# Will this change to a Trainium2 kernel pass its check?

The kernel runs 3 model parts in a row (llama1b, internvit, internlm) on the 8 cores of one Trainium2 chip. It is written with Tile and Bass and kept as a source tree under src/, which a build step joins into one file. The check builds it, runs it in the instruction-level simulator with the race detector on, and compares the outputs with a reference. The source before the change passes.

## The change

~~~diff
--- a/src/common/consts.py
+++ b/src/common/consts.py
@@ -18,7 +18,8 @@
     e.at["mask"] = pool.mark(nc.gpsimd.tensor_copy(out=a.mask[:], in_=low))
 def fixed(e):
     nc, a, dve = e.nc, e.arena, e.dve
-    for place, value in ((a.xnE[:], 0.0), (a.pick[:], 0.0), (a.kT[64:128], 0.0), (a.qT[64:128], 0.0), (a.z[:], 0.0), (a.v[:, :, :, 64:65], 1.0), (a.vecrows[:], 0.0)):
+    e.at["xnE clear"] = dve.mark(nc.vector.memset(a.xnE[:], 0.0))
+    for place, value in ((a.pick[:], 0.0), (a.kT[64:128], 0.0), (a.qT[64:128], 0.0), (a.z[:], 0.0), (a.v[:, :, :, 64:65], 1.0), (a.vecrows[:], 0.0)):
         dve.mark(nc.vector.memset(place, value))
     dve.wait(dve.last())
     e.at["fixed"] = dve.mark(nc.vector.memset(a.kT[64:65], 1.0))
--- a/src/common/exchange.py
+++ b/src/common/exchange.py
@@ -1,23 +1,23 @@
 from src.common.names import ALL
 class Exchange:
     def __init__(self, e):
-        self.e, self.first, self.sent = e, True, []
+        self.e, self.sent = e, []
     def send(self, name, out, src, tensors, after, repeat=None, rearrange=None, **sizes):
         e = self.e
         got, sent = e.gate("got_" + name, tensors[:1]), e.gate("sent_" + name, tensors[1:])
         e.pool.wait(*after, *self.sent[:-3])
-        extra = dict(bir_kernel_barrier=ALL) if self.first else {}
-        self.first = False
         kind = dict(repeat=repeat) if repeat else dict(rearrange=rearrange)
-        e.nc.gpsimd.remote_dma_broadcast_einops(out, src, remote_sem=got.sem, local_sem=sent.sem, sizes=sizes or None, **kind, **extra)
+        e.nc.gpsimd.remote_dma_broadcast_einops(out, src, remote_sem=got.sem, local_sem=sent.sem, sizes=sizes or None, **kind)
         e.at[name, "got"] = got.raise_by(16)
         e.at[name, "sent"] = sent.raise_by(e.nc.gpsimd.remote_dma_broadcast_local_sem_inc)
         self.sent.append(e.at[name, "sent"])
-    def credit(self, name, buffers, after):
+    def hello(self):
+        self.credit("hello", [], [], bir_kernel_barrier=ALL)
+    def credit(self, name, buffers, after, **how):
         e = self.e
         gate, said = e.gate("credit_" + name, []), e.gate("said_" + name, [])
         e.pool.wait(*after)
-        word = e.nc.gpsimd.remote_sem_update_broadcast(gate.sem, said.sem, replica_group_size=8, release=buffers)
+        word = e.nc.gpsimd.remote_sem_update_broadcast(gate.sem, said.sem, replica_group_size=8, release=buffers, **how)
         e.at[name] = gate.raise_by(word.ins.remote_sem_inc())
         e.at[name, "sent"] = said.raise_by(word.ins.local_sem_inc())
 
--- a/src/common/places.py
+++ b/src/common/places.py
@@ -5,7 +5,7 @@
 TOP = SLOT * SLOTS
 LATE = (TOP + 96448, TOP + 104640)
 PLAN = {
-    "hE": (SLOT * NOW, [128, 8, 768], BF),
+    "hE": (SLOT * NOW, [128, 4, 8, 256], BF),
     "ident": (TOP, [128, 128], BF),
     "mask": (TOP + 256, [128, 128], BF),
     "pick": (TOP + 512, [128, 208], BF),
@@ -39,7 +39,7 @@
     "pT": (TOP + 37408, [128, 2, 6, 4, 128], BF),
     "xE": (TOP + 49696, [128, 2048], BF),
     "xnE": (TOP + 53792, [128, 2048], BF),
-    "hsE": (TOP + 57888, [128, 48, 16], BF),
+    "hsE": (TOP + 57888, [128, 64, 16], BF),
     "part": (TOP + 49696, [128, 3, 2048], BF),
     "recvA": (TOP + 61984, [128, 3, 2048], BF),
     "recvB": (TOP + 74272, [128, 3, 2048], BF),
--- a/src/llama/attention.py
+++ b/src/llama/attention.py
@@ -23,7 +23,7 @@
 def output(e, t):
     a = e.arena
     part = a.part[:, t % 3, :]
-    mix.output(e, C, t, view(e.stream.tensor("w_o"), [2, 2048]), part, [e.stream.mark["w_o"]], [e.at[f"o{t - 3}" if t > 2 else "hE", "sent"]])
+    mix.output(e, C, t, view(e.stream.tensor("w_o"), [2, 2048]), part, [e.stream.mark["w_o"]], [e.at[f"o{t - 3}" if t > 2 else "hE5", "sent"]])
     if t == C.tiles - 1:
         e.stream.release("w_o", e.at["1part", t, "pe"])
     if t < 3:
--- a/src/llama/config.py
+++ b/src/llama/config.py
@@ -1,5 +1,5 @@
 from src.common.config import Attention
 TILES, WIDTH = 6, 2048
-DIRECT = 3
+DIRECT = 2
 ATTENTION = Attention("1", 4, TILES, True, 3 * ("adaa",) + 3 * ("aaaa",), q="qT", k="kT", v="v", p="pT", mix="mix", mixT="mixT", small="small", reads=512, inv=16)
 
--- a/src/llama/early.py
+++ b/src/llama/early.py
@@ -2,32 +2,34 @@
 from src.common.names import AF, CORES, OP
 from src.common.norm import inv_rms, over_rms
 from src.common.turn import columns
-from src.llama.config import DIRECT, WIDTH
-ROWS = slice(0, 48)
+from src.llama.config import DIRECT, TILES, WIDTH
+ROWS = slice(0, 16 * (TILES - DIRECT))
 def load(e):
     g, a = e.nc.gpsimd, e.arena
     gate = e.gate("early", [a.xE])
+    x = e.ins["llama1b_x"][128 * DIRECT :, :].rearrange("(s c j) f -> c s j f", c=CORES, j=16)
     for arm in g.switch_core_id(n=512):
-        first = 128 * DIRECT + 48 * (arm.logical % CORES)
-        g.dma_start(out=a.xE[ROWS, :], in_=e.ins["llama1b_x"][first : first + 48, :]).then_inc(gate.sem, 16)
+        g.dma_start(out=a.xE[ROWS, :], in_=x[arm.logical % CORES]).then_inc(gate.sem, 16)
     e.at["early"] = gate.raise_by(16)
 def norm(e, _=0):
     nc, a, act = e.nc, e.arena, e.act
     ss, rs = a.small[ROWS, 46:47], a.small[ROWS, 47:48]
-    act.wait(e.at["early"], e.at["fixed"])
+    act.wait(e.at["early"], e.at["xnE clear"])
     squared = act.mark(nc.scalar.activation(out=a.xnE[ROWS, :], in_=a.xE[ROWS, :], func=AF.Square, scale=WIDTH**-0.5, accum_out=ss))
     e.at["normedE"] = over_rms(e, a.xE, a.xnE, rs, ROWS, 0, inv_rms(e, rs, ss, squared, ROWS))
 def spread(e, _=0):
     nc, a, dve, g = e.nc, e.arena, e.dve, vectors.gain(e, "llama1b_g_a")
     dve.wait(e.at["llama1b_g_a"])
+    n = ROWS.stop
     def evacuate(b, k0, turned):
         dve.wait(turned)
         src = b.b[:].rearrange("p (k j) -> p j k", k=8)[:, ROWS, :]
-        gain = g[:, k0 : k0 + 8].unsqueeze(1).broadcast_to([128, 48, 8])
+        gain = g[:, k0 : k0 + 8].unsqueeze(1).broadcast_to([128, n, 8])
         return dve.mark(nc.vector.tensor_tensor(out=a.hsE[:, :, k0 : k0 + 8], in0=src, in1=gain, op=OP.mult))
     last = columns(e, a.xnE, slice(0, 128), 16, e.at["normedE"], evacuate)
-    e.exchange.send("hE", a.hE[:], a.hsE[:].rearrange("p j k -> p (j k)"), [a.hE, a.hsE], [last], repeat="R p f -> S p R f")
+    for s in range(TILES - DIRECT):
+        src = a.hsE[:, 16 * s : 16 * s + 16, :].rearrange("p j k -> p (j k)")
+        e.exchange.send(f"hE{DIRECT + s}", a.hE[:, s], src, [a.hE, a.hsE], [last], repeat="R p f -> S p R f")
 def turned(e, t, k):
-    first = 128 * (t - DIRECT)
-    return e.arena.hE[:].rearrange("p r (j k) -> p (r j) k", k=16)[:, first : first + 128, k]
+    return e.arena.hE[:, t - DIRECT].rearrange("p r (j k) -> p (r j) k", k=16)[:, :, k]
 
--- a/src/llama/front.py
+++ b/src/llama/front.py
@@ -34,7 +34,7 @@
 def tokens(e, t, k):
     if t < DIRECT:
         return e.arena.xT[:, t % 2, k, :], e.at["xT", t, k // 8]
-    return early.turned(e, t, k), e.at["hE", "got"]
+    return early.turned(e, t, k), e.at[f"hE{t}", "got"]
 def queries(e, t, part=slice(0, 16)):
     pe, wq = e.pe, view(e.stream.tensor("w_q"), [16, 256])
     if part.start == 0:
--- a/src/llama/middle.py
+++ b/src/llama/middle.py
@@ -3,14 +3,14 @@
 from src.common.names import AF, AXIS, OP
 from src.common.norm import EPS, inv_rms, over_rms
 from src.common.turn import scaled, turn
-from src.llama.config import WIDTH
+from src.llama.config import DIRECT, WIDTH
 def own(e, half):
     return e.arena.own1 if half else e.arena.own0
 def load(e, pid, half):
     nc, dst = e.nc, own(e, half)
     gate = e.gate(f"own{half}", [dst])
     if half:
-        e.sp.wait(e.at["qkv", 2])
+        e.sp.wait(e.at["qkv", DIRECT - 1])
     for c in range(2):
         for s in range(4):
             r, t = 64 * c + 16 * s, 3 * half + min(s, 2)
--- a/src/llama/plan.py
+++ b/src/llama/plan.py
@@ -1,5 +1,5 @@
 from src.common.stream import blocks, features, view
-FIRST = 5
+FIRST = 4
 def loads(ins):
     w = lambda name: ins["llama1b_w_" + name]
     x = lambda t: (("x", t), lambda s: [(s[:, 0:2048], ins["llama1b_x"][128 * t : 128 * t + 128, :])])
@@ -8,7 +8,6 @@
         ("w_q", lambda s: [(view(s, [16, 256])[:, 8 * i : 8 * i + 8], features(w("q")[:, :], 16)[:, 8 * i : 8 * i + 8]) for i in range(2)]),
         x(1),
         ("w_kv", lambda s: [(view(s, [16, 64], 1024 * i), features(w(c)[:, :], 16)) for i, c in enumerate("kv")]),
-        x(2),
         ("w_o", lambda s: [(view(s, [2, 2048]), blocks(w("o")[:, :]))]),
     ]
     for c, j in (("gate", 0), ("gate", 2), ("up", 0), ("up", 2), ("gate", 4), ("up", 4), ("gate", 6), ("up", 6)):
--- a/src/orders.py
+++ b/src/orders.py
@@ -1,5 +1,5 @@
 ATTENTION1 = """
-    F0 N0 w5 y0 w2 P0 f0 z0 F1 k0 R0 f1 Q1 h0 H0 F2 R1 f2 S0 h1 Q2 D0 H1 R2 M0 S1 D1 T0 t0 Q3 h2 H2 M1 V0 R3 S2 X0 h3 D2 T1 t1 Q4 M2
+    F0 N0 w5 P0 y0 f0 z0 w2 F1 k0 R0 f1 Q1 h0 H0 R1 S0 h1 Q2 D0 H1 R2 M0 S1 D1 T0 t0 Q3 h2 H2 M1 V0 R3 S2 X0 h3 D2 T1 t1 Q4 M2
     V1 H3 R4 W0 X1 T2 t2 h4 W1 V2 S3 X2 H4 D3 W2 S4 D4 q5 M3 k5 R5 T3 t3 h5 A0 H5 M4 C0 V3 E0 T4 B0 t4 X3 S5 D5 V4 W3 M5 X4 T5 t5
     W4 V5 a0 X5 c0 W5 b0 d0 p0 G1"""
 HIDDEN = "g2 g3 u2 p2 u3 p3 A1 C1 E1 g4 B1 g5 u4 p4 u5 p5 g6 g7 u6 p6 u7 p7 I0 I1 I2 I3 I4 s0 I5 s1 I6 s2 s3 I7"
--- a/src/schedule.py
+++ b/src/schedule.py
@@ -13,9 +13,10 @@
     vectors.load_gains(e, ["llama1b_g_a"], e.nc.scalar)
     rotary.load(e, 0, 3, e.nc.scalar)
     early.load(e)
-    warm.start(e, 12)
+    warm.start(e, 9)
     e.nc.scalar.preload_act_table_set(steps.EXP)
     consts.fill(e)
+    e.exchange.hello()
     consts.fixed(e)
     e.sp.wait(e.at["queued"])
     e.stream.want(*loads[1 : plan.FIRST])
@@ -29,7 +30,7 @@
     e.y = rank0.buffers(nc, BF)
     queues = {mybir.EngineType.SP, mybir.EngineType.Activation}
     with tc.manual_schedule(engines=queues):
-        with section(e, "main", ["load31", "load32", "load33", *in_flight("r0", "r2")]):
+        with section(e, "main", ["load30", "load31", "load32", *in_flight("r0", "r2")]):
             held = start(e)
             pid = nc.sync.partition_id()
             steps.run_early(e, orders.ATTENTION1 + " " + orders.HIDDEN, pid, held)
--- a/src/steps.py
+++ b/src/steps.py
@@ -37,11 +37,11 @@
 def after_early(e, step, pid, held):
     if step == "k0":
         consts.picker(e)
-    elif step == "F2":
+    elif step == "Q1":
         rotary.load(e, 3, 6, e.nc.sync)
         vectors.load_biases(e)
         vectors.load_gains(e, [n for n in vectors.GAINS if n != "llama1b_g_a"], e.nc.sync)
-        more(e, held, 1, e.at["hE", "got"])
+        more(e, held, 1, e.at["hE5", "got"])
         middle.load(e, pid, 0)
         more(e, held, 2)
     elif step == "Q2":
~~~

## Review

The diff moves tile 2 of the llama layer from the direct path to the early exchange path, changes the hE layout and widens hsE from 48 to 64 rows. The first question is which placements in src/common/places.py now overlap: where hE and hsE end and what lies next to them.

~~~text
$ cat -n src/common/places.py | sed -n '1,80p'
1	from math import prod
2	from src.common.names import BF, F32
3	SLOT, SLOTS = 8192, 12
4	NOW = 10
5	TOP = SLOT * SLOTS
6	LATE = (TOP + 96448, TOP + 104640)
7	PLAN = {
8	    "hE": (SLOT * NOW, [128, 8, 768], BF),
9	    "ident": (TOP, [128, 128], BF),
10	    "mask": (TOP + 256, [128, 128], BF),
11	    "pick": (TOP + 512, [128, 208], BF),
12	    "cols": (TOP + 928, [128, 8], F32),
13	    "gains": (TOP + 960, [128, 80], BF),
14	    "z": (TOP + 1312, [128, 2, 4, 65], BF),
15	    "small": (TOP + 2368, [128, 48], F32),
16	    "eps": (TOP + 2560, [128, 1], F32),
17	    "small2": (TOP + 112832, [128, 64], F32),
18	    "biased": (TOP + 113088, [128, 128], BF),
19	    "bias49": (TOP + 113344, [128, 32], BF),
20	    "half": (TOP + 113408, [128, 1], F32),
21	    "x1": (TOP + 2592, [128, 2048], F32),
22	    "own0": (TOP + 10784, [128, 2048], BF),
23	    "own1": (TOP + 86560, [128, 2048], BF),
24	    "y0": (TOP + 10784, [128, 2048], BF),
25	    "xn": (TOP + 14880, [128, 1024], BF),
26	    "junk": (TOP + 14880, [128, 2048], BF),
27	    "xn2": (TOP + 14880, [128, 1024], BF),
28	    "brow": (TOP + 16928, [33, 1024], BF),
29	    "hs": (TOP + 18976, [128, 2, 16, 48], BF),
30	    "vecrows": (TOP + 18976, [128, 128], BF),
31	    "hs2a": (TOP + 18976, [128, 8, 32], BF),
32	    "hs2b": (TOP + 19488, [128, 8, 48], BF),
33	    "hs3a": (TOP + 20256, [128, 8, 16], BF),
34	    "hs3b": (TOP + 20512, [128, 8, 64], BF),
35	    "hs4": (TOP + 21536, [128, 8, 16], BF),
36	    "blank": (TOP + 22048, [128, 512], BF),
37	    "hTA": (TOP + 22048, [128, 8, 768], BF),
38	    "silu": (TOP + 34336, [128, 2, 384], F32),
39	    "pT": (TOP + 37408, [128, 2, 6, 4, 128], BF),
40	    "xE": (TOP + 49696, [128, 2048], BF),
41	    "xnE": (TOP + 53792, [128, 2048], BF),
42	    "hsE": (TOP + 57888, [128, 48, 16], BF),
43	    "part": (TOP + 49696, [128, 3, 2048], BF),
44	    "recvA": (TOP + 61984, [128, 3, 2048], BF),
45	    "recvB": (TOP + 74272, [128, 3, 2048], BF),
46	    "xT": (TOP + 86560, [128, 2, 16, 128], BF),
47	    "qkT": (TOP + 94752, [128, 5, 768], BF),
48	    "v": (TOP + 102432, [128, 6, 1, 65], BF),
49	    "qk": (TOP + 103232, [128, 2, 5, 64], F32),
50	    "rot_a": (TOP + 105792, [128, 5, 64], F32),
51	    "rot_b": (TOP + 107072, [128, 5, 64], F32),
52	    "turned": (TOP + 108352, [128, 2, 5, 64], BF),
53	    "trig": (TOP + 109632, [128, 3, 6, 32], BF),
54	    "mix": (TOP + 110784, [128, 2, 4, 64], BF),
55	    "mixT": (TOP + 111808, [128, 2, 2, 128], BF),
56	    "hTB": (TOP + 37408, [128, 8, 768], BF),
57	    "hid": (TOP + 49696, [128, 8, 768], BF),
58	    "partL": (TOP + 61984, [128, 5, 1024], BF),
59	    "recvL": (TOP + 72224, [128, 5, 1024], BF),
60	    "recvR": (TOP + 22048, [128, 7, 1024], BF),
61	    "flat": (TOP + 91680, [128, 1024], BF),
62	    "h2Ta": (TOP + 36384, [128, 8, 256], BF),
63	    "h2Tb": (TOP + 40480, [128, 8, 384], BF),
64	    "v2": (TOP + 46624, [128, 5, 2, 65], BF),
65	    "v2T": (TOP + 47936, [128, 640], BF),
66	    "mix2": (TOP + 47936, [128, 2, 2, 64], BF),
67	    "mix2T": (TOP + 48448, [128, 2, 1, 128], BF),
68	    "q2T": (TOP + 82464, [128, 2, 640], BF),
69	    "k2T": (TOP + 85024, [128, 2, 640], BF),
70	    "p2T": (TOP + 66080, [128, 2, 5, 2, 128], BF),
71	    "part2": (TOP + 36384, [128, 5, 1024], BF),
72	    "recv2": (TOP + 72224, [128, 5, 1024], BF),
73	    "wo2": (TOP + 87584, [128, 1024], BF),
74	    "partR": (TOP + 89632, [128, 2, 1024], BF),
75	    "x1b": (TOP + 87584, [128, 1024], F32),
76	    "h3Ta": (TOP + 93728, [128, 8, 128], BF),
77	    "h3Tb": (TOP + 36384, [128, 8, 512], BF),
78	    "hid2": (TOP + 82464, [128, 4, 640], BF),
79	    "recvM": (TOP + 46624, [128, 1, 1024], BF),
80	    "partM": (TOP + 61984, [128, 5, 1024], BF),
~~~

The placements show hE ends at 81920 + 4*8*256*2 = 98304, which is TOP, and hsE ends at TOP + 57888 + 2048 = TOP + 59936, inside part[2] (TOP + 57888 to TOP + 61984). Hazards: part over hsE, hE slots 10 and 11 shared with the stream, the barrier, own1 over xT. What does mix.output, called in the attention.py hunk, do with its wait list?

~~~text
$ cat -n src/common/mix.py | sed -n '1,60p'
1	from src.common.matmul import share
2	from src.common.names import OP
3	from src.common.turn import turn
4	def values(e, c, t, ready=(), free=()):
5	    nc, a, pe, dve = e.nc, e.arena, e.pe, e.dve
6	    p, v, n = getattr(a, c.p), getattr(a, c.v), t + 1 if c.causal else c.tiles
7	    b = e.banks.next(pe)
8	    pe.wait(e.at[c.tag + "exp", t], e.at.get((c.tag + "masked", t)), *ready)
9	    for h in range(c.heads):
10	        for r in range(n):
11	            ins = nc.tensor.matmul(out=b.f[:, 65 * h : 65 * h + 65], lhsT=p[:, t % 2, r, h, :], rhs=v[:, r, h % v.shape[2], :], start=r == 0, stop=r == n - 1)
12	    e.at[c.tag + "values", t] = pe.mark(ins)
13	    o = b.f[:, 0 : 65 * c.heads].rearrange("p (h n) -> p h n", h=c.heads)
14	    at = c.inv + c.heads * (t % 2)
15	    inv = getattr(a, c.small)[:, at : at + c.heads].unsqueeze(2)
16	    dve.wait(e.at[c.tag + "values", t], e.at.get((c.tag + "mix", t - 2)))
17	    dve.wait(dve.mark(nc.vector.reciprocal(out=inv, in_=o[:, :, 64:65])), e.at.get((c.tag + "mixT", t - 2)), *free)
18	    halves, heads = (lambda x: x.rearrange("p (e j) n -> p e j n", e=2)), getattr(a, c.mix)[:, t % 2].rearrange("p (j e) n -> p e j n", e=2)
19	    b.free = e.at[c.tag + "mix", t] = dve.mark(nc.vector.tensor_tensor(out=heads, in0=halves(o[:, :, 0:64]), in1=halves(inv).broadcast_to([128, 2, c.heads // 2, 64]), op=OP.mult))
20	def columns(e, c, t):
21	    a, dve, mix, mixT = e.arena, e.dve, getattr(e.arena, c.mix), getattr(e.arena, c.mixT)
22	    b = e.banks.next(e.pe)
23	    e.pe.wait(e.at[c.tag + "mix", t])
24	    n = c.heads // 2
25	    e.at[c.tag + "mixT", t] = turn(e, b, [mix[:, t % 2, 2 * j : 2 * j + 2, :] for j in range(n)])
26	    dve.wait(e.at[c.tag + "mixT", t], e.at.get((c.tag + "part", t - 2, "pe")))
27	    b.free = e.at[c.tag + "mixed", t] = dve.mark(dve.copy(mixT[:, t % 2], b.b[:, 0 : 128 * n].rearrange("p (j n) -> p j n", j=n)))
28	def output(e, c, t, wo, part, ready=(), free=()):
29	    mixT = getattr(e.arena, c.mixT)
30	    e.pe.wait(e.at[c.tag + "mixed", t], *ready)
31	    for q, lane in enumerate(c.out_lanes[t]):
32	        cols = slice(512 * q, 512 * q + 512)
33	        pairs = [(mixT[:, t % 2, j, :], wo[:, j, cols]) for j in range(c.heads // 2)]
34	        e.at[c.tag + "part", t, "pe"], e.at[c.tag + "part", t, q] = share(e, pairs, part[:, cols], e.act if lane == "a" else e.dve, free)
~~~

mix.output passes its free list to share (mix.py line 34), so the hE5 sent wait goes to the engine that evacuates; banks are involved too. How does share in src/common/matmul.py, imported on line 1 of mix.py, wait, and how does it take and free a bank?

~~~text
$ cat -n src/common/matmul.py | sed -n '1,50p'
1	from src.common.names import AF, OP
2	HALF = 0.5
3	def chain(e, out, pairs, start=True, stop=True):
4	    last = len(pairs) - 1
5	    for i, (lhsT, rhs, *marks) in enumerate(pairs):
6	        e.pe.wait(*marks)
7	        ins = e.nc.tensor.matmul(out=out, lhsT=lhsT, rhs=rhs, start=start and i == 0, stop=stop and i == last)
8	    return e.pe.mark(ins)
9	def share(e, pairs, dst, lane, free=(), scale=None):
10	    rows = dst.shape[0]
11	    b = e.banks.next(e.pe)
12	    done = chain(e, b.f[0:rows, 0 : dst.shape[1]], pairs)
13	    lane.wait(done, *free)
14	    b.free = lane.mark(lane.copy(dst, b.f[0:rows, 0 : dst.shape[1]], scale))
15	    return done, b.free
16	def product(e, gate, up, silu, out, view, free_silu=(), free_out=()):
17	    nc, act, dve = e.nc, e.act, e.dve
18	    (bg, mg), (bu, mu) = gate, up
19	    act.wait(mg, *free_silu)
20	    m = act.mark(nc.scalar.activation(out=silu, in_=bg.f[:, 0:384], func=AF.Tanh, scale=0.5))
21	    dve.wait(m)
22	    bg.free = dve.mark(nc.vector.scalar_tensor_tensor(out=silu, in0=silu, scalar=1.0, in1=bg.f[:, 0:384], op0=OP.add, op1=OP.mult))
23	    dve.wait(mu, bg.free, *free_out)
24	    bu.free = dve.mark(nc.vector.tensor_mul(out=out, in0=view(bu.f[:, 0:384]), in1=view(silu)))
25	    return bu.free
~~~

The placements put hE at SLOT * NOW up to TOP, as computed from places.py; which lines of src/common define banks, and which lines use NOW?

~~~text
$ grep -rnE 'def |NOW|exchange\.|kernel_barrier|xnE|"fixed"|class ' src/common
src/common/mix.py:4:def values(e, c, t, ready=(), free=()):
src/common/mix.py:20:def columns(e, c, t):
src/common/mix.py:28:def output(e, c, t, wo, part, ready=(), free=()):
src/common/turn.py:2:def turn(e, bank, pieces, width=128):
src/common/turn.py:9:def columns(e, src, rows, blocks, ready, evacuate):
src/common/turn.py:16:def scaled(e, out, src, gain, bias=None):
src/common/norm.py:3:def inv_sqrt(e, out, x, scale, ready, rows=slice(0, 128)):
src/common/norm.py:8:def inv_rms(e, out, x, ready, rows=slice(0, 128), eps=EPS):
src/common/norm.py:15:def layer_norm(e, halves, rw, cuts, free):
src/common/norm.py:34:def over_rms(e, x, out, rs, rw, cut, ready, free=()):
src/common/rank0.py:13:def buffers(nc, dtype):
src/common/rank0.py:15:def transfers(e, i):
src/common/rank0.py:29:def part(e, i):
src/common/rank0.py:51:def store(e, queue, pid, name):
src/common/rank0.py:58:def store_side(e, queue, pid, side):
src/common/warm.py:1:def start(e, n):
src/common/warm.py:8:def keep(e, n):
src/common/warm.py:10:    e.pe.wait(e.at["fixed"])
src/common/config.py:3:class Attention:
src/common/arena.py:3:class Arena:
src/common/arena.py:4:    def __init__(self, nc):
src/common/arena.py:10:    def __getattr__(self, name):
src/common/sections.py:4:def section(e, name, in_flight=(), waiter=None):
src/common/sections.py:6:    def leave():
src/common/banks.py:2:class Bank:
src/common/banks.py:3:    def __init__(self, ap):
src/common/banks.py:5:class Banks:
src/common/banks.py:6:    def __init__(self, nc):
src/common/banks.py:10:    def keep(self, n):
src/common/banks.py:14:    def take(self, bank, lane):
src/common/banks.py:19:    def next(self, lane):
src/common/banks.py:22:    def row(self, n):
src/common/stream.py:2:class Stream:
src/common/stream.py:3:    def __init__(self, e, tensors, now):
src/common/stream.py:7:    def want(self, *loads):
src/common/stream.py:10:    def feed(self):
src/common/stream.py:28:    def tensor(self, key):
src/common/stream.py:31:    def release(self, key, *marks):
src/common/stream.py:34:    def join(self, slot, *marks):
src/common/stream.py:37:def view(slot, shape, at=0):
(92 lines in all)
~~~

In matmul.py lines 13 and 14 the lane waits for the product and the free list, then copies, so each copying lane for tiles 0 to 2 waits for hE5 sent. The grep was cut at 40 lines and did not show the users of NOW. How does Stream in src/common/stream.py use slots 10 and 11, which hE covers?

~~~text
$ cat -n src/common/stream.py | sed -n '1,45p'
1	SHARING = 26
2	class Stream:
3	    def __init__(self, e, tensors, now):
4	        self.e, self.tensors, self.gates = e, tensors, {}
5	        self.queue, self.free, self.slot_of, self.mark, self.n = [], [(s, ()) for s in range(now)], {}, {}, 0
6	        self.touched = set()
7	    def want(self, *loads):
8	        self.queue += loads
9	        self.feed()
10	    def feed(self):
11	        e = self.e
12	        while self.queue and self.free:
13	            key, parts = self.queue.pop(0)
14	            s, marks = self.free.pop(0)
15	            self.n += 1
16	            e.sp.wait(*marks)
17	            if self.n > SHARING or s not in self.gates:
18	                self.gates[s] = e.gate(f"load{self.n:02d}", [self.tensors[s]])
19	            gate = self.gates[s]
20	            how = {} if key[0] == "x" or key in ("w_q", "w_kv", "w_o") else dict(max_dma_last_dim=2048)
21	            for i, (out, src) in enumerate(parts(self.tensors[s])):
22	                if i and key == "w_q":
23	                    gate = e.gate(f"load{self.n:02d}b", [self.tensors[s]])
24	                e.nc.sync.dma_start(out=out, in_=src, **how).then_inc(gate.sem, 16)
25	                self.mark[key] = self.mark[key, i] = gate.raise_by(16)
26	            self.slot_of[key] = s
27	            self.touched.add(s)
28	    def tensor(self, key):
29	        self.touched.add(self.slot_of[key])
30	        return self.tensors[self.slot_of[key]]
31	    def release(self, key, *marks):
32	        self.free.append((self.slot_of[key], marks))
33	        self.feed()
34	    def join(self, slot, *marks):
35	        self.free.append((slot, marks))
36	        self.feed()
37	def view(slot, shape, at=0):
38	    n = 1
39	    for s in shape:
40	        n *= s
41	    names = "abcd"[: len(shape)]
42	    return slot[:, at : at + n].rearrange(f"p ({' '.join(names)}) -> p {' '.join(names)}", **dict(zip(names, shape)))
43	def features(w, k):
44	    return w.rearrange("(p k) n -> p k n", k=k)
45	def blocks(w):
~~~

The plan hunk lowers FIRST; the schedule hunk shortens the warm-up, adds hello and changes the in-flight names of the main section. What order do start and the sections in src/schedule.py put on the engines and what is held, and what is passed to Stream?

~~~text
$ cat -n src/schedule.py | sed -n '1,70p'
1	from concourse import mybir
2	from src import orders, steps
3	from src.common import consts, rank0, vectors, warm
4	from src.common.env import Env
5	from src.common.names import BF
6	from src.common.sections import section
7	from src.internlm import plan as lm_plan
8	from src.internvit import plan as iv_plan
9	from src.llama import early, plan, rotary
10	def start(e):
11	    loads = [*plan.loads(e.ins), *iv_plan.loads(e.ins), *lm_plan.loads(e.ins)]
12	    e.stream.want(loads[0])
13	    vectors.load_gains(e, ["llama1b_g_a"], e.nc.scalar)
14	    rotary.load(e, 0, 3, e.nc.scalar)
15	    early.load(e)
16	    warm.start(e, 12)
17	    e.nc.scalar.preload_act_table_set(steps.EXP)
18	    consts.fill(e)
19	    consts.fixed(e)
20	    e.sp.wait(e.at["queued"])
21	    e.stream.want(*loads[1 : plan.FIRST])
22	    return loads[plan.FIRST :]
23	LATER = ("y0b", "y0c", "y1a", "y1b", "y2a", "y2b")
24	def in_flight(*parts):
25	    return [way + part for way in ("got_", "sent_") for part in parts]
26	def run(tc, ins, outs):
27	    e = Env(tc, ins, outs)
28	    nc = tc.nc
29	    e.y = rank0.buffers(nc, BF)
30	    queues = {mybir.EngineType.SP, mybir.EngineType.Activation}
31	    with tc.manual_schedule(engines=queues):
32	        with section(e, "main", ["load31", "load32", "load33", *in_flight("r0", "r2")]):
33	            held = start(e)
34	            pid = nc.sync.partition_id()
35	            steps.run_early(e, orders.ATTENTION1 + " " + orders.HIDDEN, pid, held)
36	            steps.run_late(e, orders.HAND_OVER)
37	            steps.run_late(e, orders.LAYER2)
38	        rank0.store(e, nc.sync, pid, "y0a")
39	        with section(e, "rest", [f"got_{p}" for p in LATER], e.pool):
40	            steps.run_late(e, orders.LAYER2B)
41	            steps.run_late(e, orders.LAST)
42	        for name in LATER[:-2]:
43	            rank0.store(e, nc.sync, pid, name)
44	        for side in range(2):
45	            rank0.store_side(e, nc.sync, pid, side)
~~~

The steps hunk moves the step F2 work to Q1. Which function does each letter of ATTENTION1 run in src/steps.py, and what does more feed and wait for?

~~~text
$ cat -n src/steps.py | sed -n '1,75p'
1	from src.common import consts, rank0, vectors, warm
2	from src.internlm import down as lm_down
3	from src.internlm import fold as lm_fold
4	from src.internlm import front as lm_front
5	from src.internlm import tail as lm_tail
6	from src.internlm import up as lm_up
7	from src.internvit import attention as iv_attention
8	from src.internvit import down as iv_down
9	from src.internvit import fold as iv_fold
10	from src.internvit import front as iv_front
11	from src.internvit import middle as iv_middle
12	from src.internvit import project as iv_project
13	from src.internvit import tail as iv_tail
14	from src.internvit import up as iv_up
15	from src.llama import attention, early, front, hidden, middle, rotary, tail
16	EARLY = {
17	    "N": early.norm, "P": early.spread, "F": front.columns, "f": front.factors, "Q": front.project, "q": front.queries, "y": front.queries_first, "z": front.queries_last, "k": front.keys_values, "R": rotary.products,
18	    "h": rotary.sums, "H": rotary.heads, "S": attention.scores, "D": attention.maxima, "J": attention.maxima_first, "K": attention.maxima_last,
19	    "M": attention.max_rows, "T": attention.weights, "t": attention.mask, "V": attention.values, "X": attention.columns, "W": attention.output,
20	    "A": middle.residual, "C": middle.factors, "E": middle.scale, "B": middle.spread, "G": lambda e, j: hidden.run(e, 0, j), "I": lambda e, j: hidden.run(e, 1, j),
21	    "g": lambda e, j: hidden.gate(e, 0, j), "u": lambda e, j: hidden.up(e, 0, j), "p": lambda e, j: hidden.multiply(e, 0, j), "w": warm.keep,
22	    "a": lambda e, j: hidden.part(e, 0, j, "gate", range(8)), "b": lambda e, j: hidden.part(e, 0, j, "gate", range(8, 16)),
23	    "c": lambda e, j: hidden.part(e, 0, j, "up", range(8)), "d": lambda e, j: hidden.part(e, 0, j, "up", range(8, 16)), "s": lm_fold.run,
24	}
25	LATE = {
26	    "L": tail.left, "a": tail.sum_left, "n": iv_front.norm, "p": iv_front.spread, "R": lambda e, i: (tail.right(e, 2 * i), tail.right(e, 2 * i + 1)), "r": tail.right, "c": tail.right_piece, "Y": tail.sum_right,
27	    "Q": iv_project.run, "v": iv_project.value_rows, "S": iv_attention.scores, "D": iv_attention.maxima, "M": iv_attention.max_rows,
28	    "T": iv_attention.weights, "V": iv_attention.values, "X": iv_attention.columns, "W": iv_attention.output,
29	    "e": iv_middle.early, "N": iv_middle.norm, "P": iv_middle.spread, "U": iv_up.run, "G": iv_down.run, "Z": iv_tail.run,
30	    "b": rank0.part, "w": warm.keep, "s": lm_fold.run, "y": lm_front.norm, "z": lm_front.spread, "K": lm_up.run, "J": lm_down.run, "O": lm_tail.run,
31	}
32	EXP, LN_EXP, GELU = "exp_and_others", "natural_log_exp_and_others", "gelu_apprx_tanh_and_others"
33	def more(e, held, n, *marks):
34	    e.sp.wait(*marks)
35	    e.stream.want(*held[:n])
36	    del held[:n]
37	def after_early(e, step, pid, held):
38	    if step == "k0":
39	        consts.picker(e)
40	    elif step == "F2":
41	        rotary.load(e, 3, 6, e.nc.sync)
42	        vectors.load_biases(e)
43	        vectors.load_gains(e, [n for n in vectors.GAINS if n != "llama1b_g_a"], e.nc.sync)
44	        more(e, held, 1, e.at["hE", "got"])
45	        middle.load(e, pid, 0)
46	        more(e, held, 2)
47	    elif step == "Q2":
48	        consts.bias_rows(e)
49	    elif step == "W0":
50	        vectors.turn_biases(e)
51	    elif step == "A0":
52	        more(e, held, 1, e.at["o2", "got"])
53	    elif step == "B0":
54	        more(e, held, 2, e.at["h0", "got"])
55	        middle.load(e, pid, 1)
56	    elif step == "B1":
57	        more(e, held, len(held), e.at["h1", "got"])
58	    elif step == "W5":
59	        attention.send(e, 3)
60	        e.pool.wait(e.stream.mark["w_gate", 4])
61	        attention.send(e, 4)
62	        attention.send(e, 5)
63	        more(e, held, 3, e.at["o5", "got"])
64	        through = [lane.last() for lane in (e.pe, e.act, e.dve, e.pool)]
65	        e.stream.join(12, *through)
66	        e.stream.join(13, *through)
67	    elif step == "I0":
68	        tail.clear(e)
69	        iv_fold.load(e, 0, [e.at["columns", 1]])
70	    elif step == "I3":
71	        iv_fold.run(e, 0)
72	        iv_fold.load(e, 1, [e.at["fold", 0]])
73	    elif step == "s1":
74	        iv_fold.run(e, 1)
75	    elif step == "s3":
~~~

steps.py lines 34 to 46 show SP waits for the hE got mark before w_o. exchange.py's hunk shows that send waits for self.sent[:-3], a list that is still empty at the hE5 send, since only hE2 to hE4 are in self.sent by then; and the wait list of W2, which overwrites hsE, names hE5 sent alone. What do the docs say of the order in which remote sends from one queue complete?

~~~text
$ grep -rnE '[Rr]emote.*(order|complet|queue|FIFO|ring|outstanding|flight)|(in order|FIFO|same queue|happens.before|bir_kernel_barrier)' docs
(library or docs, not printed)
~~~

docs/trainium-docs/engines/05-dma-engines.md line 425 says that, for descriptors in a single queue of a single SDMA engine, completion of a later one guarantees that an earlier one is through with its reads but not with its writes, which bears on hsE; collectives.md line 380 asks for a remote DMA into a peer to come after a handshake with a replica group that includes the peer. Do lib's remote send and semaphore-update texts set queue order, outstanding limits and the scope of the entry barrier?

~~~text
$ grep -rnE 'def (remote_dma_broadcast_einops|remote_sem_update_broadcast)|bir_kernel_barrier.*(must|first|before|wait|only|every)|[Rr]emote.*(in order|ring|earlier|finished reading|outstanding|at most|same queue|FIFO)' lib/concourse
(library or docs, not printed)
~~~

The lib grep pointed to lib/concourse/tile.py lines 952 and 1256 and bass.py line 811 for the two calls, but settled no ordering. What does the Tile wrapper at tile.py line 952 say of a source released or overwritten before the local semaphore, and of the barrier argument?

~~~text
$ cat -n lib/concourse/tile.py | sed -n '952,1031p'
(library or docs, not printed)
~~~

Those tile.py lines did not say whether a later send's local semaphore orders an earlier send's read, so hsE stays open. The consts hunk adds a mark for the xnE clear, and the early.py hunk makes norm wait for it in place of fixed. Which engine writes eps and the tiles of norm and spread in src/common/consts.py, and does another marker still cover them?

~~~text
$ cat -n src/common/consts.py | sed -n '1,50p'
1	from src.common.names import AXIS, OP
2	from src.common.norm import EPS
3	MASKED = -float(2**30)
4	def diagonal(nc, out, in_, pattern, fill=0.0, op=OP.is_equal, base=0):
5	    return nc.gpsimd.affine_select(out=out, in_=in_, pattern=pattern, compare_op=op, fill=fill, base=base, channel_multiplier=1)
6	def fill(e):
7	    nc, a, pool = e.nc, e.arena, e.pool
8	    one, low, dig = a.x1[:, 0:128], a.x1[:, 128:256], a.x1[:, 256:384].rearrange("p (i b) -> p i b", b=8)
9	    nc.gpsimd.memset(one, 1.0)
10	    e.at["queued"] = pool.mark(nc.gpsimd.memset(low, 0.0))
11	    pool.wait(e.at["queued"])
12	    e.at["dig"] = pool.mark(diagonal(nc, dig, one.rearrange("p (i b) -> p i b", b=8), [[-1, 16], [-16, 8]]))
13	    pool.wait(pool.mark(diagonal(nc, one, one, [[-1, 128]])))
14	    e.at["ident"] = pool.mark(nc.gpsimd.tensor_copy(out=a.ident[:], in_=one))
15	    e.at["eps"] = pool.mark(nc.gpsimd.memset(a.eps[:], EPS))
16	    e.at["half"] = pool.mark(nc.gpsimd.memset(a.half[:], -0.5))
17	    pool.wait(pool.mark(diagonal(nc, low, low, [[-1, 128]], MASKED, OP.is_ge)))
18	    e.at["mask"] = pool.mark(nc.gpsimd.tensor_copy(out=a.mask[:], in_=low))
19	def fixed(e):
20	    nc, a, dve = e.nc, e.arena, e.dve
21	    for place, value in ((a.xnE[:], 0.0), (a.pick[:], 0.0), (a.kT[64:128], 0.0), (a.qT[64:128], 0.0), (a.z[:], 0.0), (a.v[:, :, :, 64:65], 1.0), (a.vecrows[:], 0.0)):
22	        dve.mark(nc.vector.memset(place, value))
23	    dve.wait(dve.last())
24	    e.at["fixed"] = dve.mark(nc.vector.memset(a.kT[64:65], 1.0))
25	def bias_rows(e):
26	    nc, a, pool = e.nc, e.arena, e.pool
27	    one = a.x1[:, 400:432]
28	    pool.wait(pool.mark(nc.gpsimd.memset(one, 1.0)))
29	    pool.wait(pool.mark(diagonal(nc, a.bias49[:], one, [[0, 32]], base=-49)))
30	    pool.wait(pool.mark(diagonal(nc, one, one, [[0, 32]], base=-48)))
31	    groups = lambda x: x.rearrange("p (g n) -> p g n", g=4)
32	    ident, ones = groups(a.x1[:, 0:128]), one.unsqueeze(1).broadcast_to([128, 4, 32])
33	    e.at["bias rows"] = pool.mark(nc.gpsimd.tensor_tensor(out=groups(a.biased[:]), in0=ident, in1=ones, op=OP.add))
34	    pool.settle()
35	def picker(e):
36	    nc, a, dve = e.nc, e.arena, e.dve
37	    dig, ones = a.x1[:, 256:384].rearrange("p (i b) -> p i b", b=8), a.x1[:, 384:400]
38	    dve.wait(e.at["dig"])
39	    dve.wait(dve.mark(nc.vector.tensor_reduce(out=ones, in_=dig, axis=AXIS.X, op=OP.add)))
40	    e.at["pick"] = dve.mark(nc.vector.tensor_copy(out=a.pick[:, 96:112], in_=ones))
~~~

In consts.py pool writes ident and eps (lines 14 and 15) and DVE clears xnE, so fixed never marked eps or ident. One open hazard is part[2] over hsE, with the hE3 and hE4 sends not waited for. Does lib order an earlier remote read before a later one's completion?

~~~text
$ grep -rnE '(finish|finished|done|complete)[a-z]* reading|read[s]? .*(in order|in-order|queue order|ring order)|earlier (send|trigger|read|descriptor|transfer|DMA|dma)|same (ring|queue).*(order|before|after)|(ring|queue)'"'"'s (earlier|previous|order)' lib/concourse
(library or docs, not printed)
~~~

The last grep in lib showed no rule for the read order of sends from one core; the docs line 425 gives one only per queue of one SDMA engine, and no printed line puts the four sends on one. Does the check report a race at part[2] over hsE?

## Verdict

1. The change splits the hE send into four, hE2 to hE5, each reading 16 rows of hsE and each with its own sent semaphore.
2. places.py: hE takes 4*8*256*2 = 16384 bytes from 81920 and ends at 98304, which is TOP; stream.py line 5 frees slots 0 to 9 at first. hsE ends at TOP + 57888 + 2048 = TOP + 59936, below recvA at TOP + 61984. Both fit.
3. consts.py lines 14, 15 and 21: pool writes ident and eps, DVE clears xnE, so the old fixed mark covered only xnE here; the new mark covers it. The wait for eps in norm.py was not read.
4. own1 (TOP + 86560 to TOP + 90656) lies on xT[0]; the wait moves to qkv 1, likely the last reader of xT.
5. The risk that weighs most: part[2] is TOP + 57888 to TOP + 61984 and overwrites hsE. Before, the single hE sent mark covered the whole read. Now mix.py line 34 and matmul.py lines 13 and 14 make the copying lane wait for hE5 sent alone. The list self.sent[:-3] is empty at the hE5 send, so that send does not wait for hE2, hE3 or hE4 sent either.
6. The docs give a read order for descriptors that share both SDMA engine and queue, but no line read ties these sends to it. Likely outcome: the W2 copy races with the hE3 and hE4 reads.

Forecast: data race.

## The check

~~~text
tile_stack_llama1b_internvit_internlm.py: 52 modules, 1650 lines
E   concourse.bass_interp.WorkerRaceCondition: Worker process crashed during simulation: 1 (exit code 1), 2 (exit code 1), 3 (exit code 1), 4 (exit code 1), 5 (exit code 1), 6 (exit code 1), 7 (exit code 1), 8 (exit code 1)
E   Worker 1 raised bass_rust.RaceCondition: Single-core race (core 0)
E   WRITE(timed_kernel/part_143) without proper synchronization with prior op READ(timed_kernel/hsE_142) that updates sent_hE3 to 16, but this WRITE only waited on sent_hE3 >= 0. The prior op reads the source of core 0's remote-DMA group 2: 6 of 8 directions arrived; core 0 semaphore 119: arrival value 2, this WRITE is ordered after 16; core 6 semaphore 119: arrival value 10, this WRITE is ordered after 0; core 5 semaphore 119: arrival value 10, this WRITE is ordered after 0; core 3 semaphore 119: arrival value 10, this WRITE is ordered after 0; core 2 semaphore 119: arrival value 12, this WRITE is ordered after 0; core 1 semaphore 119: arrival value 10, this WRITE is ordered after 0 (semaphore values counted in increments since the start of the program).
E   Prior Instruction I-1347 :  PL RemoteDMABroadcastHostgenTriggerAnt out=[dt.bfloat16@timed_kernel/hE_108_set+2048:[[8192, 128], [1, 2048]]] in=[dt.bfloat16@timed_kernel/hsE_142_set+256:[[1024, 128], [1, 256]]] contiguous_bytes=512 remote_sem=119 remote_sem_name=got_hE3 local_sem_update=SyncUpdate(sync_type='semaphore', id=120, ant_name='sent_hE3', update_mode='sem-add-imm', update_value=16, update_reg=None) src_stride_d=0 src_stride_i=262144 src_stride_j=0 dst_stride_s=512 dst_stride_i=262144 dst_stride_j=0 dim_i=128 dim_j=1 dst_shared=False cce=0 cce_dtype=0 replica_group_size=8 port_peer_only=False  layer=timed_kernel
E   Current Instruction I-1931 : ACT TensorCopy wait:S[pe]>=54 out=[dt.bfloat16@timed_kernel/part_143_set+4096:[[6144, 128], [1, 512]]] in=[dt.float32@banks_set+3072:[[4096, 128], [1, 512]]]  update:S[act]++1 layer=timed_kernel
E   Prior READ AP: PhysicalAccessPattern(ap=[[1024, 128], [1, 256]], offset=256, dtype=dt.bfloat16, dynamic_ap_info=None, memref='timed_kernel/hsE_142', memsetref='timed_kernel/hsE_142_set', shape_register=None, bass_ap=None)
E   Current WRITE AP: PhysicalAccessPattern(ap=[[6144, 128], [1, 512]], offset=4096, dtype=dt.bfloat16, dynamic_ap_info=None, memref='timed_kernel/part_143', memsetref='timed_kernel/part_143_set', shape_register=None, bass_ap=None)
E   Shadow view of prior READ:150
E   Shadow view of current WRITE:595
E   Prior Instruction Traceback:
E     File "test_sim_stack_llama1b_internvit_internlm.py", line 1161, in test_tile_stack_llama1b_internvit_internlm
E       _rtest()
E     File "test_sim_stack_llama1b_internvit_internlm.py", line 867, in test_tile_stack_llama1b_internvit_internlm
E       _ret = tile_stack_llama1b_internvit_internlm_kernel(tc, ins, outs)
E     File "src/main.py:6, in tile_stack_llama1b_internvit_internlm_kernel
E       schedule__run(tc, ins, outs)
E     File "src/schedule.py:36, in schedule__run
E       steps__run_early(e, orders__ATTENTION1 + " " + orders__HIDDEN, pid, held)
E     File "src/steps.py:108, in steps__run_early
E       steps__EARLY[step[0]](e, int(step[1]))
E     File "src/llama/early.py:32, in llama_early__spread
E       e.exchange.send(f"hE{llama_config__DIRECT + s}", a.hE[:, s], src, [a.hE, a.hsE], [last], repeat="R p f -> S p R f")
E     File "src/common/exchange.py:10, in send
E       e.nc.gpsimd.remote_dma_broadcast_einops(out, src, remote_sem=got.sem, local_sem=sent.sem, sizes=sizes or None, **kind)
E     File "concourse/bass.py", line 830, in remote_dma_broadcast_einops
E   Current Instruction Traceback:
E     File "test_sim_stack_llama1b_internvit_internlm.py", line 1161, in test_tile_stack_llama1b_internvit_internlm
E       _rtest()
E     File "test_sim_stack_llama1b_internvit_internlm.py", line 867, in test_tile_stack_llama1b_internvit_internlm
E       _ret = tile_stack_llama1b_internvit_internlm_kernel(tc, ins, outs)
E     File "src/main.py:6, in tile_stack_llama1b_internvit_internlm_kernel
E       schedule__run(tc, ins, outs)
E     File "src/schedule.py:36, in schedule__run
E       steps__run_early(e, orders__ATTENTION1 + " " + orders__HIDDEN, pid, held)
E     File "src/steps.py:108, in steps__run_early
E       steps__EARLY[step[0]](e, int(step[1]))
E     File "src/llama/attention.py:26, in llama_attention__output
E       common_mix__output(e, llama_config__ATTENTION, t, common_stream__view(e.stream.tensor("w_o"), [2, 2048]), part, [e.stream.mark["w_o"]], [e.at[f"o{t - 3}" if t > 2 else "hE5", "sent"]])
E     File "src/common/mix.py:34, in common_mix__output
...
E     File "src/common/lanes.py:21, in copy
E       return (self.eng.copy if act else self.eng.tensor_copy)(out=out, in_=in_)
E   caused by RuntimeError: in instruction I-1931: OpDebugInfo(OpDebugInfoData { op_name: None, tensorizer_id: None, filename: Some("tile_stack_llama1b_internvit_internlm.py"), lineno: Some(208), bass_funcname: Some("common_lanes__Lane.copy"), kernel_name: Some("test_tile_stack_llama1b_internvit_internlm:timed_kernel"), 
E   (The other workers' errors are in this exception's `raised`, and on stderr.)
1 failed
~~~

## Finding the cause

The check names the ACT copy I-1931 into part bytes and the unordered read of hsE by the hE3 send: only hE5 sent is in the list that attention.py line 26 passes. Which imports and other waits does src/llama/attention.py have around that call, so that the missing marks can be named there?

~~~text
$ cat -n src/llama/attention.py | sed -n '1,50p'
1	from src.common import mix, softmax
2	from src.common.stream import view
3	from src.common.rows import BY_ROWS
4	from src.llama.config import ATTENTION as C
5	def scores(e, t):
6	    softmax.scores(e, C, t, [e.at["heads", t], e.at["mask"], e.at["fixed"]])
7	def maxima(e, t):
8	    softmax.maxima(e, C, t)
9	def maxima_first(e, t):
10	    softmax.maxima(e, C, t, part=slice(0, 2))
11	def maxima_last(e, t):
12	    softmax.maxima(e, C, t, part=slice(2, 4))
13	def max_rows(e, t):
14	    softmax.max_rows(e, C, t, e.dve if t == 4 else None)
15	def weights(e, t):
16	    softmax.weights(e, C, t)
17	def mask(e, t):
18	    softmax.mask(e, C, t)
19	def values(e, t):
20	    mix.values(e, C, t)
21	def columns(e, t):
22	    mix.columns(e, C, t)
23	def output(e, t):
24	    a = e.arena
25	    part = a.part[:, t % 3, :]
26	    mix.output(e, C, t, view(e.stream.tensor("w_o"), [2, 2048]), part, [e.stream.mark["w_o"]], [e.at[f"o{t - 3}" if t > 2 else "hE5", "sent"]])
27	    if t == C.tiles - 1:
28	        e.stream.release("w_o", e.at["1part", t, "pe"])
29	    if t < 3:
30	        send(e, t)
31	def send(e, t):
32	    a = e.arena
33	    dst = a.recvB if t > 2 else a.recvA
34	    after = [e.at["1part", t, q] for q in range(4)]
35	    e.exchange.send(f"o{t}", dst[:, t % 3 : t % 3 + 1, :], a.part[:, t % 3 : t % 3 + 1, :], [dst, a.part], after, **BY_ROWS)
~~~

A cure is to wait for every sent mark that the shared bytes depend on. Which lines of src name a send of hE or wait for one of its sent or got marks?

~~~text
$ grep -rnE 'hE|hsE' src
src/llama/front.py:37:    return early.turned(e, t, k), e.at[f"hE{t}", "got"]
src/llama/early.py:28:        return dve.mark(nc.vector.tensor_tensor(out=a.hsE[:, :, k0 : k0 + 8], in0=src, in1=gain, op=OP.mult))
src/llama/early.py:31:        src = a.hsE[:, 16 * s : 16 * s + 16, :].rearrange("p j k -> p (j k)")
src/llama/early.py:32:        e.exchange.send(f"hE{DIRECT + s}", a.hE[:, s], src, [a.hE, a.hsE], [last], repeat="R p f -> S p R f")
src/llama/early.py:34:    return e.arena.hE[:, t - DIRECT].rearrange("p r (j k) -> p (r j) k", k=16)[:, :, k]
src/llama/attention.py:26:    mix.output(e, C, t, view(e.stream.tensor("w_o"), [2, 2048]), part, [e.stream.mark["w_o"]], [e.at[f"o{t - 3}" if t > 2 else "hE5", "sent"]])
src/common/places.py:8:    "hE": (SLOT * NOW, [128, 4, 8, 256], BF),
src/common/places.py:42:    "hsE": (TOP + 57888, [128, 64, 16], BF),
src/steps.py:44:        more(e, held, 1, e.at["hE5", "got"])
~~~

The copying lane must be able to wait for several semaphores. How does wait in src/common/lanes.py, which the traceback names at line 21, take its marks and attach them to an instruction?

~~~text
$ cat -n src/common/lanes.py | sed -n '1,60p'
1	from src.common.names import AF, OP
2	class Lane:
3	    def __init__(self, tc, eng, name):
4	        self.eng, self.name, self.sem, self.count, self.seen = eng, name, tc.alloc_semaphore(name), 0, {}
5	    def mark(self, ins):
6	        ins.then_inc(self.sem, 1)
7	        self.count += 1
8	        return self.sem, self.count
9	    def last(self):
10	        return self.sem, self.count
11	    def settle(self):
12	        self.wait(self.last())
13	    def wait(self, *marks):
14	        for m in marks:
15	            if m is not None and self.seen.get(m[0].num, 0) < m[1]:
16	                self.eng.wait_ge(*m)
17	                self.seen[m[0].num] = m[1]
18	    def copy(self, out, in_, scale=None):
19	        act = self.name == "act"
20	        if scale is None:
21	            return (self.eng.copy if act else self.eng.tensor_copy)(out=out, in_=in_)
22	        if act:
23	            return self.eng.activation(out=out, in_=in_, func=AF.Copy, scale=scale)
24	        return self.eng.tensor_scalar(out=out, in0=in_, scalar1=scale, scalar2=None, op0=OP.mult)
25	class Gate:
26	    def __init__(self, tc, name, tensors):
27	        self.name, self.sem, self.count, self.tensors = name, tc.alloc_semaphore(name), 0, tensors
28	    def raise_by(self, n):
29	        self.count += n
30	        return self.sem, self.count
~~~

lanes.py lines 13 to 17 take any number of marks and skip those already seen, and attention.py line 26 is the place of the wait; the grep over src found no other wait for a sent mark of hE by name. Does the check pass when the list holds the sent marks of all four sends?

The race detector names the ACT copy I-1931 of step W2, which writes part[2] at element offset 4096, against the read of hsE by the hE3 send, ordered only after sent_hE3 >= 0. places.py puts part[2] at TOP + 57888, where hsE begins (TOP + 49696 + 2 * 4096). The change split one send into four in early.py lines 30 to 32, each with its own sent semaphore, but attention.py line 26 passes only the hE5 mark to mix.output, and matmul.py line 13 makes the copying lane wait for that list. The list self.sent[:-3] is empty at the hE5 send, so that send waits for no earlier one; hE3, for one, may still be reading. Before the change one sent mark covered the whole of hsE.

~~~diff
--- a/src/llama/attention.py
+++ b/src/llama/attention.py
@@ -1,7 +1,7 @@
 from src.common import mix, softmax
 from src.common.stream import view
 from src.common.rows import BY_ROWS
-from src.llama.config import ATTENTION as C
+from src.llama.config import ATTENTION as C, DIRECT
 def scores(e, t):
     softmax.scores(e, C, t, [e.at["heads", t], e.at["mask"], e.at["fixed"]])
 def maxima(e, t):
@@ -23,7 +23,8 @@
 def output(e, t):
     a = e.arena
     part = a.part[:, t % 3, :]
-    mix.output(e, C, t, view(e.stream.tensor("w_o"), [2, 2048]), part, [e.stream.mark["w_o"]], [e.at[f"o{t - 3}" if t > 2 else "hE5", "sent"]])
+    sends = [f"o{t - 3}"] if t > 2 else [f"hE{s}" for s in range(DIRECT, C.tiles)]
+    mix.output(e, C, t, view(e.stream.tensor("w_o"), [2, 2048]), part, [e.stream.mark["w_o"]], [e.at[name, "sent"] for name in sends])
     if t == C.tiles - 1:
         e.stream.release("w_o", e.at["1part", t, "pe"])
     if t < 3:
~~~

The lanes that copy part for tiles 0 to 2 wait for the sent semaphores of hE2, hE3, hE4 and hE5, so the race between part and hsE should go away. The four separate sends and the earlier start stay as they are. The check likely passes.

~~~text
tile_stack_llama1b_internvit_internlm.py: 52 modules, 1651 lines
Relative error of output 0 in the simulator: 4.198e-03
Relative error of output 1 in the simulator: 5.557e-03
Relative error of output 2 in the simulator: 6.660e-03
1 passed
~~~

The fix was run again with one part left out at a time (lines of the changed kernel):
- src/llama/attention.py:4: needed; without it: E   NameError: name 'DIRECT' is not defined
- src/llama/attention.py:26: needed; without it: E   concourse.bass_interp.WorkerRaceCondition: Worker process crashed during simulation: 1 (exit code 1), 2 (exit code 1), 3 (exit code 1), 4 (exit code 1), 5 (exit code 1), 6 (exit code 1), 7 (exit c

## Why

In src/common/places.py, part[2] and hsE both begin at TOP + 57888. The change split the one send from hsE in src/llama/early.py into four, hE2 to hE5, each with its own sent semaphore, but of these marks src/llama/attention.py line 26 passed only hE5's to the lanes that copy into part for tiles 0 to 2. The race detector stopped the run at an ACT copy into part: the prior read of hsE was the hE3 send's, and sent_hE3 was waited for only to 0. With all four marks in the list the check passed. The marks of hE2 and hE4 were not tried apart. In these runs, overwriting hsE's bytes held when the wait list had the sent mark of each send reading hsE, and failed when it had only the last one's.

Read before the verdict: src/common/places.py:1-80, src/common/mix.py:1-60, src/common/matmul.py:1-50, src/common/stream.py:1-45, src/schedule.py:1-70, src/steps.py:1-75, lib/concourse/tile.py:952-1031, src/common/consts.py:1-50.
